# Will this change to a Trainium2 kernel pass its check?

The kernel runs 3 model parts in a row (granite350, mixerl, yuan) on the 8 cores of one Trainium2 chip. It is written with Tile and Bass and kept as a source tree under src/, which a build step joins into one file. The check builds it, runs it in the instruction-level simulator with the race detector on, and compares the outputs with a reference. The source before the change passes.

## The change

~~~diff
--- a/src/common/exchange.py
+++ b/src/common/exchange.py
@@ -17,6 +17,7 @@
         self.send(out[:], _flat(src[:], 1), rearrange="R p (S f) -> S p R f")
     def pair(self, out, src):
         sem = self._next()
+        out, src = (_flat(t, 1) for t in (out, src))
         for arm in self.tc.SwitchCoreId([mybir.EngineType.Pool], n=128):
             peer = get_cc_xor_peer_info(arm.logical % 128, 1)
             self.cc.remote_dma(out.bitcast(I32), src.bitcast(I32), remote_sem=sem, pid=peer.peer_pid, routing_id=peer.peer_routing_id, dma_engine_mask=peer.peer_dma_mask)
--- a/src/granite350/mixout.py
+++ b/src/granite350/mixout.py
@@ -1,4 +1,4 @@
-from src.common import norms, transpose
+from src.common import norms, transpose, warm
 from src.common.types import ALU, BF
 from src.granite350 import config as C
 from src.granite350 import mlp, plan
@@ -28,18 +28,19 @@
         out = ar.bank(6 + n).bitcast(BF)
         S.pe.wait(S.dve, rows[n])
         flips.append(transpose.blocks(S, nc, c.ident, [out[:, 128 * i : 128 * i + 128] for i in range(4)], [plan.tile(m.x1b[:], 4 * n + i) for i in range(4)]))
-    for e, x in enumerate((m.xe[:, 0], m.xl[:, 1])):
-        x = x.rearrange("p (t k) -> p k t", k=8)
+    ready = []
+    for e in (mlp.EARLY, mlp.LATE):
         for n in range(2):
             gain = k.g_m[:, 4 * n : 4 * n + 4].unsqueeze(2).broadcast_to((128, 4, 64))
             S.dve.wait(S.pe, flips[n])
             src = ar.bank(6 + n).bitcast(BF)[:, 0:512].rearrange("p (k t) -> p k t", k=4)[:, :, 64 * e : 64 * e + 64]
-            last = nc.vector.tensor_tensor(x[:, 4 * n : 4 * n + 4, :], src, gain, op=ALU.mult)
-        S.dve.mark(last)
-        S.leave(S.dve, (m.xe, m.xl)[e])
+            last = nc.vector.tensor_tensor(m.xs[e][:, 4 * n : 4 * n + 4, :], src, gain, op=ALU.mult)
+        ready.append(S.dve.mark(last))
+        S.leave(S.dve, m.xs[e])
         if e == 0:
             c.turn_rows(S, nc, ar.bank(3))
             fold.products(S, nc, k, 2)
+            warm.keep(S, nc, k, 0, 6)
     for n in range(2):
         half = slice(512 * n, 512 * n + 512)
         S.dve.mark(nc.vector.scalar_tensor_tensor(m.x1[:, half], ar.bank(4 + n), C.RESIDUAL, m.x[:, half], op0=ALU.mult, op1=ALU.add))
@@ -47,12 +48,18 @@
     S.act.wait(S.dve, rows[1])
     ss = norms.square_sum(S, nc, m.junk[:], m.x1b[:], k.ss2)
     S.pool.wait(S.act, ss)
-    S.act.wait(S.pool, norms.rsqrt(S, nc, k.r2, k.ss2, 1 / C.DIM, C.EPS, c.half[:]))
+    r2 = norms.rsqrt(S, nc, k.r2, k.ss2, 1 / C.DIM, C.EPS, c.half[:])
+    S.act.wait(S.dve, ready[0])
+    nc.scalar.copy(m.xT[0][:, :, 0:64], m.xs[0][:])
+    S.act.wait(S.pool, r2)
     for e in (mlp.EARLY, mlp.LATE):
         last = nc.scalar.copy(m.fo[mlp.rows(e, False), :], k.r2[mlp.rows(e, True), :])
     S.act.mark(last)
-    S.leave(S.act, m.fo, m.x1b, m.junk, m.small, m.mixT, ar.pairs[1])
-    S.leave(S.pe, m.mixT, m.x1b, *ar.pairs)
+    S.leave(S.act, m.fo)
+    S.act.wait(S.dve, ready[1])
+    S.act.mark(nc.scalar.copy(m.xT[1][:, :, 64:128], m.xs[1][:]))
+    S.leave(S.act, *m.xs, *m.xT, m.x1b, m.junk, m.small, m.mixT, ar.pairs[1])
+    S.leave(S.pe, m.mixT, m.x1b, c.ident, c.zeros, *ar.pairs)
     S.leave(S.dve, m.x, m.x1, m.x1b, m.small, c.cols, *ar.pairs)
     S.leave(S.pool, m.small, c.half)
 
--- a/src/granite350/mlp.py
+++ b/src/granite350/mlp.py
@@ -3,7 +3,7 @@
 from src.common.types import ACT, ALU, BF
 from src.granite350 import config as C
 EARLY, LATE = 0, 1
-BANKS = (dict(w_gate=(0, 1), w_up=(2, 3), flip=(4, 5), down=(6, 7)), dict(w_gate=(6, 7), w_up=(2, 3), flip=(1, 4), down=(6, 7)))
+BANKS = dict(w_gate=(0, 1), w_up=(2, 3), flip=(4, 5), down=(6, 7))
 def rows(e, own):
     a = 64 * (e if own else 1 - e)
     return slice(a, a + 64)
@@ -16,34 +16,35 @@
     S.leave(S.dve, fr, small)
 def factor(k, e):
     return k.g.small[:, 8 + e : 9 + e]
-def products(S, nc, k, e, name):
-    tile, marks = (k.g.xe, k.g.xl)[e], []
-    x = tile[:].rearrange("p h (r k) -> p k (h r)", k=8)
+def products(S, nc, k, e, name, ready=()):
+    x, marks = k.g.xT[e], []
     for h in range(2):
         w = k.stream.tiles[f"{name}{h}"]
+        if ready:
+            S.pe.wait(S.dve, ready[h])
         for n in range(2):
             pairs = [(x[:, 4 * h + i, :], w[:, i, 512 * n : 512 * n + 512]) for i in range(4)]
-            marks.append(accumulate(S, nc, k.arena.bank(BANKS[e][name][n]), pairs, first=h == 0, last=h == 1))
-    S.leave(S.pe, tile, *[k.stream.tiles[f"{name}{h}"] for h in range(2)], *[k.arena.pairs[b // 2] for b in BANKS[e][name][:1]])
+            marks.append(accumulate(S, nc, k.arena.bank(BANKS[name][n]), pairs, first=h == 0, last=h == 1))
+    S.leave(S.pe, x, *[k.stream.tiles[f"{name}{h}"] for h in range(2)], k.arena.pairs[BANKS[name][0] // 2])
     return marks[2:]
 def gate(S, nc, k, e, marks):
     done = []
     for n in range(2):
         S.act.wait(S.pe, marks[n])
-        done.append(S.act.mark(nc.scalar.activation(k.g.sg[n][:], k.arena.bank(BANKS[e]["w_gate"][n]), ACT.Silu, scale=factor(k, e))))
-    S.leave(S.act, k.g.small, *k.g.sg, k.arena.pairs[BANKS[e]["w_gate"][0] // 2])
+        done.append(S.act.mark(nc.scalar.activation(k.g.sg[n][:], k.arena.bank(BANKS["w_gate"][n]), ACT.Silu, scale=factor(k, e))))
+    S.leave(S.act, k.g.small, *k.g.sg, k.arena.pairs[BANKS["w_gate"][0] // 2])
     return done
 def up(S, nc, k, e, marks, gated):
     done = []
     for n in range(2):
         S.dve.wait(S.pe, marks[n])
         S.dve.wait(S.act, gated[n])
-        bank = k.arena.bank(BANKS[e]["w_up"][n])
+        bank = k.arena.bank(BANKS["w_up"][n])
         done.append(S.dve.mark(nc.vector.scalar_tensor_tensor(k.g.hid[n][:], bank, factor(k, e), k.g.sg[n][:], op0=ALU.mult, op1=ALU.mult)))
     return done
 def flip(S, nc, k, e, n, ready, line, copy):
     m = k.g
-    out = k.arena.bank(BANKS[e]["flip"][n]).bitcast(BF)
+    out = k.arena.bank(BANKS["flip"][n]).bitcast(BF)
     S.pe.wait(S.dve, ready)
     units = m.hid[n][:].rearrange("p (c i) -> p i c", i=4)
     t = transpose.blocks(S, nc, k.consts.ident, [out[:, 128 * i : 128 * i + 128] for i in range(4)], [units[:, i, :] for i in range(4)])
@@ -55,10 +56,10 @@
         if ready[f]:
             S.pe.wait(*ready[f])
         pairs = [(k.g.hidT[:, 2 * e + f, i, :], w[:, i, 512 * n : 512 * n + 512]) for i in range(4)]
-        mark = accumulate(S, nc, k.arena.bank(BANKS[e]["down"][n]), pairs, first=f == 0, last=f == 1)
+        mark = accumulate(S, nc, k.arena.bank(BANKS["down"][n]), pairs, first=f == 0, last=f == 1)
     return mark
 def evacuate(S, nc, k, e, n, mark):
-    m, half, bank = k.g, slice(512 * n, 512 * n + 512), k.arena.bank(BANKS[e]["down"][n])
+    m, half, bank = k.g, slice(512 * n, 512 * n + 512), k.arena.bank(BANKS["down"][n])
     own, other = rows(e, True), rows(e, False)
     S.act.wait(S.pe, mark)
     S.act.mark(nc.scalar.activation(m.part[other, half], bank[other, :], ACT.Copy, scale=C.RESIDUAL))
@@ -66,30 +67,39 @@
     S.dve.mark(nc.vector.scalar_tensor_tensor(m.x1[own, half], bank[own, :], C.RESIDUAL, m.x1[own, half], op0=ALU.mult, op1=ALU.add))
 def early(S, nc, k, fills):
     m, ar = k.g, k.arena
+    ready = [S.dve.mark(nc.vector.tensor_copy(m.xT[0][:, 4 * h : 4 * h + 4, 64:128], m.xr[0][:, 4 * h : 4 * h + 4, :])) for h in range(2)]
+    fills[0]()
     factors(S, nc, k)
-    marks = products(S, nc, k, EARLY, "w_gate")
+    S.act.mark(nc.scalar.copy(m.xT[1][:, :, 0:64], m.xr[1][:]))
+    S.leave(S.act, m.xT[1], m.xr[1])
+    marks = products(S, nc, k, EARLY, "w_gate", ready)
     S.act.wait(S.dve, k.factors_ready)
     gated = gate(S, nc, k, EARLY, marks)
-    fills[0]()
+    fills[1]()
     hid = up(S, nc, k, EARLY, products(S, nc, k, EARLY, "w_up"), gated)
     ready = [flip(S, nc, k, EARLY, n, hid[n], line, copy) for n, (line, copy) in enumerate(((S.act, nc.scalar.copy), (S.dve, nc.vector.tensor_copy)))]
-    fills[1]()
     for n in range(2):
         evacuate(S, nc, k, EARLY, n, down(S, nc, k, EARLY, n, ready))
     S.leave(S.pe, m.hidT, *m.hid, k.consts.ident, *[k.stream.tiles[f"w_down{h}"] for h in range(2)], *ar.pairs)
-    S.leave(S.dve, m.x1, m.hidT, *m.hid, *m.sg, m.small, *ar.pairs)
+    S.leave(S.dve, m.xT[0], m.xr[0], m.x1, m.hidT, *m.hid, *m.sg, m.small, *ar.pairs)
     S.leave(S.act, m.part, m.hidT, m.small, *ar.pairs)
-def late_hidden(S, nc, k):
+def late_gate(S, nc, k):
+    gate(S, nc, k, LATE, products(S, nc, k, LATE, "w_gate"))
+def late_up(S, nc, k):
     m, ar = k.g, k.arena
-    nc.scalar.preload_act_table(ACT.Silu)
-    gated = gate(S, nc, k, LATE, (0, 0))
-    nc.scalar.preload_act_table(ACT.Gelu_apprx_tanh)
-    hid = up(S, nc, k, LATE, products(S, nc, k, LATE, "w_up"), gated)
+    hid = up(S, nc, k, LATE, products(S, nc, k, LATE, "w_up"), (0, 0))
     for n in range(2):
         flip(S, nc, k, LATE, n, hid[n], S.act, nc.scalar.copy)
-    S.leave(S.pe, *m.hid, k.consts.ident, *ar.pairs[0:3])
+    S.leave(S.pe, *m.hid, k.consts.ident, ar.pairs[2])
     S.leave(S.dve, *m.hid, *m.sg, m.small, ar.pairs[1])
-    S.leave(S.act, m.hidT, ar.pairs[0], ar.pairs[2])
+    S.leave(S.act, m.hidT, ar.pairs[2])
+def late_down(S, nc, k):
+    m, ar = k.g, k.arena
+    for n in range(2):
+        evacuate(S, nc, k, LATE, n, down(S, nc, k, LATE, n))
+    S.leave(S.pe, m.hidT, *[k.stream.tiles[f"w_down{h}"] for h in range(2)], ar.pairs[3])
+    S.leave(S.act, m.part, ar.pairs[3])
+    S.leave(S.dve, m.x1, ar.pairs[3])
 def output(S, nc, k, e):
     m, own = k.g, rows(e, True)
     for n in range(2):
--- a/src/granite350/order.py
+++ b/src/granite350/order.py
@@ -24,17 +24,19 @@
     with k.beats.section("granite_own") as S:
         attention.run(S, nc, k)
         mixout.run(S, nc, k)
-        blank(S, nc, k, k.y.y0)
-    for out, src in ((g.xe[:, 1], g.xe[:, 0]), (g.xl[:, 0], g.xl[:, 1]), (g.fr[:], g.fo[:])):
-        ex.pair(out, src)
-    k.stream.batch("y_in3", behind=(g.xe, g.xl, g.fr))
-    def gated():
-        fold.run(S, nc, k, (0,))
-        blank(S, nc, k, *k.y.y2)
+    for out, src in ((g.xr[0], g.xs[0]), (g.xr[1], g.xs[1]), (g.fr, g.fo)):
+        ex.pair(out[:], src[:])
+    k.stream.batch("y_in3", behind=(*g.xr, g.fr))
+    def first():
+        mixer_fold.scale(S, nc, k)
+        S.pool.wait(S.dve, S.dve.n)
+        blank(S, nc, k.y.y0, *k.y.y2)
     with k.beats.section("granite_early") as S:
-        mixer_fold.scale(S, nc, k)
-        mlp.early(S, nc, k, (gated, lambda: fold.run(S, nc, k, (1,))))
+        mlp.early(S, nc, k, (first, lambda: fold.scale(S, nc, k, 0)))
     ex.pair(g.got[mlp.rows(mlp.EARLY, True), :], g.part[mlp.rows(mlp.EARLY, False), :])
+    with k.beats.section("granite_late_gate") as S:
+        mlp.late_gate(S, nc, k)
+    fold.section(k, 0, 1, scaled=True)
     with k.beats.section("granite_output") as S:
         mlp.output(S, nc, k, mlp.EARLY)
 
--- a/src/granite350/plan.py
+++ b/src/granite350/plan.py
@@ -27,10 +27,11 @@
         x1=at("rope_a", "x1", [128, 1024], F32),
         hidT=at("rope_b", "hidT", [128, 4, 4, 128]),
         x1b=at("qr", "x1b", [128, 1024]),
-        xe=ar.place("g_xe", [128, 2, 512], BF, RECV + 28736),
-        xl=ar.place("g_xl", [128, 2, 512], BF, RECV + 30784),
-        got=ar.place("g_got", [128, 1024], BF, RECV + 32832),
-        fr=ar.place("g_fr", [128, 1], F32, RECV + 34880),
+        xs=[at("xo", f"xs{e}", [128, 8, 64], at=1024 * e) for e in range(2)],
+        xr=[ar.place(f"g_xr{e}", [128, 8, 64], BF, RECV + 28736 + 1024 * e) for e in range(2)],
+        xT=[at("hT", "xT0", [128, 8, 128]), at("qT", "xT1", [128, 8, 128], at=2048)],
+        got=ar.place("g_got", [128, 1024], BF, RECV + 30784),
+        fr=ar.place("g_fr", [128, 1], F32, RECV + 32832),
         fo=at("small2", "fo", [128, 1], F32, 448),
         sg=[at("p", f"sg{i}", [128, 512], F32, 2048 * i) for i in range(2)],
         hid=[at("mixN", f"hid{i}", [128, 512], at=1024 * i) for i in range(2)],
--- a/src/mixerl/channels.py
+++ b/src/mixerl/channels.py
@@ -1,8 +1,8 @@
 from src.common import norms, transpose
 from src.common.matmul import accumulate
 from src.common.types import ACT, BF, F32
-from src.granite350 import mlp
 from src.mixerl import config as C
+from src.yuan import fold as yuan_fold
 NORM_BANKS = (4, 5, 0)
 def factors(S, nc, k):
     m, c = k.m, k.consts
@@ -52,19 +52,13 @@
 def first(S, nc, k):
     m, c, ar = k.m, k.consts, k.arena
     k.hT_ready = {}
-    late = [mlp.down(S, nc, k, mlp.LATE, n) for n in range(2)]
+    S.dve.wait(S.act, yuan_fold.scale(S, nc, k, 3))
     factors(S, nc, k)
     norm(S, nc, k, C.FIRST)
     up(S, nc, k, C.FIRST)
     S.pe.wait(S.act, k.gelu_done[0])
     norm(S, nc, k, C.LAST)
-    for n in range(2):
-        mlp.evacuate(S, nc, k, mlp.LATE, n, late[n])
-    S.leave(S.pe, k.g.hidT, *[k.stream.tiles[f"w_down{h}"] for h in range(2)])
-    S.leave(S.act, k.g.part)
-    S.leave(S.dve, k.g.x1)
-    S.pe.wait(S.act, S.act.n)
-    S.pe.wait(S.dve, S.dve.n)
+    yuan_fold.add(S, nc, k, 3)
     for j in C.FIRST:
         down(S, nc, k, j)
     k.gelu_done = []
--- a/src/mixerl/hand.py
+++ b/src/mixerl/hand.py
@@ -1,8 +1,10 @@
 from src.common import norms
+from src.common.types import ACT
 from src.granite350.config import EARLY
 from src.mixerl import config as C
 def run(S, nc, k):
     g, m, c = k.g, k.m, k.consts
+    nc.scalar.preload_act_table(ACT.Gelu_apprx_tanh)
     norms.layernorm(S, nc, m.hn[0:EARLY, :], g.y0[0:EARLY, :], m.small[0:EARLY, 0:16], C.EPS, c.half[0:EARLY, :])
     S.leave(S.dve, g.y0, m.hn, m.small)
     S.leave(S.pool, m.small, c.half)
--- a/src/mixerl/order.py
+++ b/src/mixerl/order.py
@@ -1,5 +1,4 @@
 from src.common import warm
-from src.common.types import ACT
 from src.granite350 import mlp
 from src.granite350.config import EARLY
 from src.mixerl import channels, hand, output, tokens
@@ -13,25 +12,24 @@
     with section("mixer_hand") as S:
         hand.run(S, nc, k)
     ex.send(m.ht[:], m.hn[0:EARLY, :], **own)
-    with section("granite_late_gate") as S:
-        mlp.products(S, nc, k, mlp.LATE, "w_gate")
+    with section("granite_late_up") as S:
+        mlp.late_up(S, nc, k)
         S.pool.mark(nc.gpsimd.tensor_copy(k.consts.ident32[:], k.consts.ident[:]))
         S.leave(S.pool, k.consts.ident, k.consts.ident32)
-        nc.scalar.preload_act_table(ACT.Gelu_apprx_tanh)
-    yuan_fold.section(k, 2, 4)
-    k.stream.batch("y_in4", behind=(m.xt, m.ht), sent=(m.hn,))
+    yuan_fold.section(k, 1, 2)
+    k.stream.batch("y_in5", behind=(m.xt, m.ht), sent=(m.hn,))
     with section("mixer_tokens") as S:
         tokens.run(S, nc, k)
     ex.gather_rows(m.x2full, m.x2b)
-    with section("granite_late_hidden") as S:
-        mlp.late_hidden(S, nc, k)
-    k.stream.batch("y_in7", behind=(m.x2full,), sent=(m.x2b,))
+    yuan_fold.section(k, 2, 3)
+    with section("granite_late_down") as S:
+        mlp.late_down(S, nc, k)
+    ex.pair(g.got[mlp.rows(mlp.LATE, True), :], g.part[mlp.rows(mlp.LATE, False), :])
+    k.stream.batch("y_down1", behind=(m.x2full,), sent=(m.x2b,))
     with section("mixer_channels") as S:
         channels.first(S, nc, k)
-    ex.pair(g.got[mlp.rows(mlp.LATE, True), :], g.part[mlp.rows(mlp.LATE, False), :])
     for j in C.FIRST:
         ex.scatter(m.got[j], m.part[j])
-    k.stream.batch("y_down1", behind=(m.x2full,))
     yuan_fold.section(k, 4, 6)
     with section("mixer_last") as S:
         channels.last(S, nc, k)
--- a/src/mixerl/tokens.py
+++ b/src/mixerl/tokens.py
@@ -1,7 +1,7 @@
 from src.common.types import ACT, ALU, F32
 def run(S, nc, k):
     m, ar = k.m, k.arena
-    places = [ar.bank(b)[:, 0:128] for b in (4, 5, 0)]
+    places = [ar.bank(b)[:, 0:128] for b in (4, 5, 6)]
     for src, vec, op in ((m.ht, k.g_t, ALU.mult), (m.h, k.b_t, ALU.add)):
         t = S.dve.settle(nc.vector.tensor_tensor(m.h[:], src[:], vec[:].unsqueeze(1).broadcast_to((128, 3, 128)), op=op))
     S.pe.wait(S.dve, t)
@@ -33,7 +33,7 @@
         last = nc.vector.scalar_tensor_tensor(m.x2[:, j, :], places[j], k.b_td[:, j : j + 1], m.xt[:, j, :], op0=ALU.add, op1=ALU.add)
     S.dve.settle(last)
     S.dve.mark(nc.vector.tensor_tensor(m.x2[:], m.x2[:], k.b_dn[:].unsqueeze(1).broadcast_to((128, 3, 128)), op=ALU.add))
-    S.leave(S.pe, w, m.h, m.gt, *ar.pairs[0:3])
+    S.leave(S.pe, w, m.h, m.gt, *ar.pairs)
     S.leave(S.act, m.gt, k.consts.cols, *ar.pairs[0:2])
-    S.leave(S.dve, m.ht, m.h, m.xt, m.x2, k.consts.cols, k.g_t, k.b_t, k.b_dn, ar.pairs[0], ar.pairs[2])
+    S.leave(S.dve, m.ht, m.h, m.xt, m.x2, k.consts.cols, k.g_t, k.b_t, k.b_dn, *ar.pairs[2:4])
 
--- a/src/results.py
+++ b/src/results.py
@@ -1,9 +1,8 @@
 from src.yuan.config import UNITS
-def blank(S, nc, k, *tiles):
+def blank(S, nc, *tiles):
     for t in tiles:
-        out = t[:].rearrange("p c f -> p (c f)").rearrange("p (n f) -> p n f", f=128)
-        S.act.mark(nc.scalar.copy(out, k.consts.zeros[:, 0:128].unsqueeze(1).broadcast_to(out.shape)))
-        S.leave(S.act, t, k.consts.zeros)
+        S.pool.mark(nc.gpsimd.memset(t[:], 0.0))
+        S.leave(S.pool, t)
 def store(k, outs):
     g, m, y, start = k.g, k.m, k.y, k.nc.sync.dma_start
     for j in range(2):
--- a/src/setup.py
+++ b/src/setup.py
@@ -31,15 +31,16 @@
     granite_plan.loads(k.stream, k.w)
     mixer_plan.loads(k.stream, mw, "m_up")
     granite_plan.loads_down(k.stream, k.w)
+    yuan_plan.loads_in(k.stream, yw, range(0, 2))
     mixer_plan.loads(k.stream, mw, "m_tok")
-    yuan_plan.loads_in(k.stream, yw, range(0, 4))
+    yuan_plan.loads_in(k.stream, yw, range(2, 4))
     mixer_plan.loads(k.stream, mw, "m_down")
     yuan_plan.loads_in(k.stream, yw, range(4, 8))
     yuan_plan.loads_down(k.stream, yw)
     k.beats = Beats(tc)
     k.sems = {n: tc.alloc_semaphore(f"in_{n}") for n in ("x", "cos", "sin", "gains", "late", "rows", *k.rows)}
     g, m, y = k.g, k.m, k.y
-    buffers = [g.kall, g.vall, g.xe, g.xl, g.fr, g.got, m.xt, m.ht, m.x2full, *m.got, *m.y1, *y.got, y.y0, *y.y2]
+    buffers = [g.kall, g.vall, *g.xr, g.fr, g.got, m.xt, m.ht, m.x2full, *m.got, *m.y1, *y.got, y.y0, *y.y2]
     stack.enter_context(tc.manual_schedule())
     k.ex = Exchange(tc, stack, buffers, 26)
     return k
--- a/src/yuan/fold.py
+++ b/src/yuan/fold.py
@@ -1,14 +1,22 @@
 from src.common.types import ACT, ALU
 def run(S, nc, k, blocks):
     for i in blocks:
-        w = k.stream.tiles[f"y_in{i}"]
-        second = w[:, 2:4, :].rearrange("p a n -> p (a n)")
-        first = w[:, 0:2, :].rearrange("p a n -> p (a n)")
-        S.dve.wait(S.act, S.act.mark(nc.scalar.activation(second, second, ACT.Copy, scale=k.g_y[:, 8 + i : 9 + i])))
-        S.dve.mark(nc.vector.scalar_tensor_tensor(first, first, k.g_y[:, i : i + 1], second, op0=ALU.mult, op1=ALU.add))
-        S.leave(S.act, w, k.consts.cols)
-        S.leave(S.dve, w, k.consts.cols)
-def section(k, a, b):
+        S.dve.wait(S.act, scale(S, nc, k, i))
+        add(S, nc, k, i)
+def _halves(k, i):
+    w = k.stream.tiles[f"y_in{i}"]
+    return w, *(w[:, a : a + 2, :].rearrange("p a n -> p (a n)") for a in (0, 2))
+def scale(S, nc, k, i):
+    w, _, second = _halves(k, i)
+    done = S.act.mark(nc.scalar.activation(second, second, ACT.Copy, scale=k.g_y[:, 8 + i : 9 + i]))
+    S.leave(S.act, w, k.consts.cols)
+    return done
+def add(S, nc, k, i):
+    w, first, second = _halves(k, i)
+    S.dve.mark(nc.vector.scalar_tensor_tensor(first, first, k.g_y[:, i : i + 1], second, op0=ALU.mult, op1=ALU.add))
+    S.leave(S.dve, w, k.consts.cols)
+def section(k, a, b, scaled=False):
     with k.beats.section(f"yuan_fold{a}") as S:
-        run(S, k.nc, k, range(a, b))
+        for i in range(a, b):
+            add(S, k.nc, k, i) if scaled else run(S, k.nc, k, (i,))
 
~~~

## Review

The diff moves the Granite exchange tiles, the yuan weight batches, the fold order and the blanking of output tiles. Which files does src/ hold, so that placement, streams, sections and exchanges can be located?

~~~text
$ wc -l src/*
    1 src/NAME
  206 src/build.py
   41 src/common/arena.py
   50 src/common/consts.py
   41 src/common/exchange.py
    5 src/common/matmul.py
   20 src/common/norms.py
    7 src/common/reduce.py
   38 src/common/section.py
   35 src/common/stream.py
    4 src/common/transpose.py
    5 src/common/types.py
   11 src/common/warm.py
   52 src/granite350/attention.py
    7 src/granite350/config.py
   70 src/granite350/front.py
   24 src/granite350/keys.py
   57 src/granite350/mixout.py
   99 src/granite350/mlp.py
   39 src/granite350/order.py
   66 src/granite350/plan.py
   56 src/granite350/probs.py
   52 src/granite350/query.py
   13 src/granite350/rope.py
   28 src/granite350/scores.py
   11 src/main.py
   82 src/mixerl/channels.py
    5 src/mixerl/config.py
   20 src/mixerl/fold.py
    8 src/mixerl/hand.py
   52 src/mixerl/order.py
    7 src/mixerl/output.py
   39 src/mixerl/plan.py
   38 src/mixerl/tokens.py
   20 src/results.py
   12 src/schedule.py
   45 src/setup.py
    5 src/yuan/config.py
   13 src/yuan/fold.py
   71 src/yuan/hidden.py
   34 src/yuan/norm.py
   24 src/yuan/order.py
    8 src/yuan/output.py
   40 src/yuan/plan.py
 1561 total
~~~

The listing showed the sizes of the files, with src/granite350/plan.py at 66 lines as the place of the Granite tiles. In which cells do x, hT, qT, mixN and the rope tiles lie, and at which offsets do the RECV tiles lie?

~~~text
$ cat -n src/granite350/plan.py | sed -n '1,66p'
1	from types import SimpleNamespace
2	from src.common.arena import RECV
3	from src.common.types import BF, F32
4	ORDER = "(h p k) -> p h k"
5	def tensors(ar):
6	    def at(cell, name, shape, dtype=BF, at=0):
7	        return ar.cell(cell, "g_" + name, shape, dtype, at)
8	    return SimpleNamespace(
9	        x=at("x", "x", [128, 1024]),
10	        y0=at("y0", "y0", [128, 1024]),
11	        hT=at("hT", "hT", [128, 8, 128]),
12	        rope_a=at("rope_a", "rope_a", [128, 1024], F32),
13	        rope_b=at("rope_b", "rope_b", [128, 1024], F32),
14	        kr=at("kr", "kr", [128, 256]),
15	        v=at("v", "v", [128, 256]),
16	        qr=at("qr", "qr", [128, 1024]),
17	        vx=at("vx", "vx", [128, 8, 4, 65]),
18	        kT=at("kT", "kT", [128, 4, 8, 128]),
19	        kTp=ar.place("g_kTp", [128, 4, 6, 128], BF, RECV + 36928),
20	        qT=at("qT", "qT", [128, 4, 8, 4, 16]),
21	        p=[at("p", f"p{i}", [128, 512], at=1024 * i) for i in range(4)],
22	        mixT=at("mixT", "mixT", [128, 2, 4, 128]),
23	        mixN=at("mixN", "mixN", [128, 2, 4, 2, 64]),
24	        small=at("small", "small", [128, 64], F32),
25	        mrow=at("small", "mrow", [128, 16], at=256),
26	        junk0=at("mixT", "junk0", [128, 1024]),
27	        x1=at("rope_a", "x1", [128, 1024], F32),
28	        hidT=at("rope_b", "hidT", [128, 4, 4, 128]),
29	        x1b=at("qr", "x1b", [128, 1024]),
30	        xe=ar.place("g_xe", [128, 2, 512], BF, RECV + 28736),
31	        xl=ar.place("g_xl", [128, 2, 512], BF, RECV + 30784),
32	        got=ar.place("g_got", [128, 1024], BF, RECV + 32832),
33	        fr=ar.place("g_fr", [128, 1], F32, RECV + 34880),
34	        fo=at("small2", "fo", [128, 1], F32, 448),
35	        sg=[at("p", f"sg{i}", [128, 512], F32, 2048 * i) for i in range(2)],
36	        hid=[at("mixN", f"hid{i}", [128, 512], at=1024 * i) for i in range(2)],
37	        junk=at("qT", "junk", [128, 1024]),
38	        part=at("xs", "part", [128, 1024]),
39	        kall=ar.place("g_kall", [128, 8, 256], BF, RECV),
40	        vall=ar.place("g_vall", [128, 8, 256], BF, RECV + 4096),
41	    )
42	def tile(x, t):
43	    return x.rearrange("p (h c k) -> p h k c", h=2, k=4)[:, t // 4, t % 4, :]
44	def loads(stream, w):
45	    def rows(name, h, cols=slice(0, 1024)):
46	        return w[name].rearrange("(h p k) n -> p h k n", h=2, k=4)[:, h, :, cols]
47	    def narrow(name):
48	        part = (w[name].rearrange("(h p k) n -> p h (k n)", h=2, k=4), lambda t: t[:].rearrange("p (h k) n -> p h (k n)", h=2))
49	        stream.add(name, [128, 8, 256], [part])
50	    def queries(n):
51	        parts = [(rows("w_q", h, slice(512 * n, 512 * n + 512)), lambda t, h=h: t[:, 4 * h : 4 * h + 4, :]) for h in range(2)]
52	        stream.add(f"w_q{n}", [128, 8, 512], parts)
53	    narrow("w_k")
54	    queries(0)
55	    narrow("w_v")
56	    queries(1)
57	    wo = w["w_o"].rearrange("(kp kv g e) n -> kp kv e g n", kp=2, kv=2, g=4)
58	    for kp in range(2):
59	        stream.add(f"w_o{kp}", [128, 4, 1024], [(wo[kp, kv], lambda t, kv=kv: t[64 * kv : 64 * kv + 64]) for kv in range(2)])
60	    for name in ("w_gate", "w_up"):
61	        for h in range(2):
62	            stream.add(f"{name}{h}", [128, 4, 1024], [(rows(name, h), lambda t: t[:])])
63	def loads_down(stream, w):
64	    down = w["w_down"].rearrange("(f p k) n -> f p k n", f=2, k=4)
65	    for f in range(2):
66	        stream.add(f"w_down{f}", [128, 4, 1024], [(down[f], lambda t: t[:])])
~~~

The listing gave src/common/section.py at 38 lines, which likely defines wait, mark, leave and settle. What does leave register for the next section?

~~~text
$ cat -n src/common/section.py | sed -n '1,38p'
1	class Line:
2	    def __init__(self, eng, sem):
3	        self.eng, self.sem, self.n, self.met = eng, sem, 0, {}
4	    def mark(self, inst):
5	        inst.then_inc(self.sem, 1)
6	        self.n += 1
7	        return self.n
8	    def settle(self, inst):
9	        self.wait(self, self.mark(inst))
10	        return self.n
11	    def wait(self, line, n):
12	        if n > self.met.get(line, 0):
13	            self.eng.wait_ge(line.sem, n)
14	            self.met[line] = n
15	class Section:
16	    def __init__(self, tc, sems, name):
17	        self.tc, self.name, self.done = tc, name, {}
18	        nc = tc.nc
19	        self.pe, self.act, self.dve, self.pool = (Line(e, s) for e, s in zip((nc.tensor, nc.scalar, nc.vector, nc.gpsimd), sems))
20	    def __enter__(self):
21	        self.body = self.tc.tile_critical(name=self.name, done=self.done)
22	        self.body.__enter__()
23	        return self
24	    def __exit__(self, *exc):
25	        for line in (self.pe, self.act, self.dve, self.pool):
26	            if line.n:
27	                self.done.setdefault((line.sem, line.n), [])
28	        return self.body.__exit__(*exc)
29	    def leave(self, line, *tensors):
30	        if line.n:
31	            self.done.setdefault((line.sem, line.n), []).extend(t[:] for t in tensors)
32	class Beats:
33	    def __init__(self, tc):
34	        self.tc, self.k = tc, 0
35	        self.sets = [[tc.alloc_semaphore(f"{e}{i}") for e in ("pe", "act", "dve", "pool")] for i in range(2)]
36	    def section(self, name):
37	        self.k += 1
38	        return Section(self.tc, self.sets[self.k % 2], name)
~~~

Those lines gave two alternating sets of section semaphores; Section.leave files tiles under (semaphore, count). In which order does src/mixerl/order.py run its sections, batches and exchanges around the late Granite half?

~~~text
$ cat -n src/mixerl/order.py | sed -n '1,52p'
1	from src.common import warm
2	from src.common.types import ACT
3	from src.granite350 import mlp
4	from src.granite350.config import EARLY
5	from src.mixerl import channels, hand, output, tokens
6	from src.mixerl import config as C
7	from src.yuan import fold as yuan_fold
8	from src.yuan import hidden as yuan_hidden
9	def run(k):
10	    nc, g, m, ex, section = k.nc, k.g, k.m, k.ex, k.beats.section
11	    own = dict(rearrange="R (j i) (S f) -> S (i R) j f", sizes={"i": 16})
12	    ex.send(m.xt[:], g.y0[0:EARLY, :], **own)
13	    with section("mixer_hand") as S:
14	        hand.run(S, nc, k)
15	    ex.send(m.ht[:], m.hn[0:EARLY, :], **own)
16	    with section("granite_late_gate") as S:
17	        mlp.products(S, nc, k, mlp.LATE, "w_gate")
18	        S.pool.mark(nc.gpsimd.tensor_copy(k.consts.ident32[:], k.consts.ident[:]))
19	        S.leave(S.pool, k.consts.ident, k.consts.ident32)
20	        nc.scalar.preload_act_table(ACT.Gelu_apprx_tanh)
21	    yuan_fold.section(k, 2, 4)
22	    k.stream.batch("y_in4", behind=(m.xt, m.ht), sent=(m.hn,))
23	    with section("mixer_tokens") as S:
24	        tokens.run(S, nc, k)
25	    ex.gather_rows(m.x2full, m.x2b)
26	    with section("granite_late_hidden") as S:
27	        mlp.late_hidden(S, nc, k)
28	    k.stream.batch("y_in7", behind=(m.x2full,), sent=(m.x2b,))
29	    with section("mixer_channels") as S:
30	        channels.first(S, nc, k)
31	    ex.pair(g.got[mlp.rows(mlp.LATE, True), :], g.part[mlp.rows(mlp.LATE, False), :])
32	    for j in C.FIRST:
33	        ex.scatter(m.got[j], m.part[j])
34	    k.stream.batch("y_down1", behind=(m.x2full,))
35	    yuan_fold.section(k, 4, 6)
36	    with section("mixer_last") as S:
37	        channels.last(S, nc, k)
38	    warm.waiting(k, 7, 8)
39	    with section("granite_late_output") as S:
40	        mlp.output(S, nc, k, mlp.LATE)
41	    for j in C.FIRST:
42	        with section(f"mixer_output{j}") as S:
43	            output.run(S, nc, k, j)
44	    ex.gather_rows(m.y1[0], m.y1o[0])
45	    with section("yuan_pad") as S:
46	        yuan_hidden.pad_weights(S, nc, k)
47	    k.stream.batch("y_down2", behind=(m.got[0], m.got[1]))
48	    with section("mixer_down2") as S:
49	        channels.down(S, nc, k, 2)
50	    ex.scatter(m.got[2], m.part[2])
51	    yuan_fold.section(k, 6, 8)
52	    warm.waiting(k, 7, 20)
~~~

The blank of y0 moves from ACT in granite_own to Pool in granite_early. Where do the yuan tiles lie?

~~~text
$ cat -n src/yuan/plan.py | sed -n '1,40p'
1	from types import SimpleNamespace
2	from src.common.arena import RECV
3	from src.common.types import BF, F32
4	from src.yuan import config as C
5	def tensors(ar):
6	    def at(cell, name, shape, dtype=BF, at=0):
7	        return ar.cell(cell, "y_" + name, shape, dtype, at)
8	    def recv(at, name, shape):
9	        return ar.place("y_" + name, shape, BF, RECV + at)
10	    return SimpleNamespace(
11	        yT=at("rope_b", "yT", [128, 8, 256]),
12	        rt=at("qr", "rt", [128, 2, 128], F32),
13	        rb=at("qr", "rb", [128, 256], F32, 1024),
14	        junk=[at("xs", "junk0", [128, 1024]), at("xo", "junk1", [128, 1024])],
15	        hid=at("vx", "hid", [128, 6, 256]),
16	        tg=[at("mixT", f"tg{i}", [128, 256], F32, 1024 * i) for i in range(2)],
17	        tu=[at("mixN", f"tu{i}", [128, 256], F32, 1024 * i) for i in range(2)],
18	        sg=[at("x", f"sg{i}", [128, 256], F32, 1024 * i) for i in range(2)],
19	        part=[at("kT", f"part{i}", [128, 1024], at=2048 * i) for i in range(4)],
20	        out=[at("vx", f"out{i}", [128, 128], at=3072 + 256 * i) for i in range(4)],
21	        small=at("small", "small", [128, 8], F32),
22	        got=[recv(28736 + 2048 * i, f"got{i}", [128, 8, 128]) for i in range(4)],
23	        y0=recv(36928, "y0all", [128, 7, 1024]),
24	        y2=[recv(2048 * i, f"y2all{i}", [128, 7, 128]) for i in range(4)],
25	    )
26	def loads_in(stream, w, blocks):
27	    for i in blocks:
28	        parts = []
29	        for half in range(2):
30	            for q, name in enumerate(("w_gate", "w_up")):
31	                row = C.HALF * half + 128 * i
32	                parts.append((w[name][row : row + 128, :], lambda t, n=2 * half + q: t[:, n, :]))
33	        stream.add(f"y_in{i}", [128, 4, C.OWN], parts)
34	def loads_down(stream, w):
35	    for i in range(3):
36	        parts = []
37	        for q in range(2):
38	            a, n = C.HID[2 * i + q]
39	            parts.append((w["w_down"][a : a + n, :], lambda t, q=q, n=n: t[0:n, q, :]))
40	        stream.add(f"y_down{i}", [128, 2, C.DIM], parts, slot=(11, 12, 10)[i])
~~~

The blank of y0 lies over RECV plus 36928, the place of g_kTp. The hazards are section waits without done entries, PSUM banks, lost Pool or PE waits, g_got now on y got1, and the warm bank. What does channels.py wait on before down?

~~~text
$ cat -n src/mixerl/channels.py | sed -n '1,80p'
1	from src.common import norms, transpose
2	from src.common.matmul import accumulate
3	from src.common.types import ACT, BF, F32
4	from src.granite350 import mlp
5	from src.mixerl import config as C
6	NORM_BANKS = (4, 5, 0)
7	def factors(S, nc, k):
8	    m, c = k.m, k.consts
9	    for j in range(C.TILES):
10	        last = nc.vector.bn_aggr(m.small[:, 16 * j : 16 * j + 2], m.x2full[:, :, 384 + 12 * j : 396 + 12 * j].bitcast(F32))
11	    S.pool.wait(S.dve, S.dve.mark(last))
12	    var = m.small[:, 0 : 16 * C.TILES].rearrange("p (j s) -> p j s", s=16)[:, :, 1]
13	    S.dve.wait(S.pool, norms.rsqrt(S, nc, var, var, 1.0, C.EPS, c.half[:].broadcast_to((128, C.TILES))))
14	def norm(S, nc, k, tiles):
15	    m, c, ar = k.m, k.consts, k.arena
16	    for j in tiles:
17	        src = m.x2full[:, :, 128 * j : 128 * j + 128]
18	        h = S.dve.mark(norms.apply(nc, m.hj[j][:].rearrange("p (c f) -> p c f", c=8), src, m.small[:, 16 * j : 16 * j + 2]))
19	        S.pe.wait(S.dve, h)
20	        out = ar.bank(NORM_BANKS[j]).bitcast(BF)
21	        cols = m.hj[j][:].rearrange("p (q i) -> p i q", i=8)
22	        t = transpose.blocks(S, nc, c.ident, [out[:, 128 * i : 128 * i + 128] for i in range(8)], [cols[:, i, :] for i in range(8)])
23	        line, copy = ((S.act, nc.scalar.copy), (S.dve, nc.vector.tensor_copy))[j > 0]
24	        line.wait(S.pe, t)
25	        k.hT_ready[j] = (line, line.mark(copy(m.hT[:, :, 128 * j : 128 * j + 128], out.rearrange("p (i t) -> p i t", i=8))))
26	def up(S, nc, k, group):
27	    m, ar = k.m, k.arena
28	    w = k.stream.tiles["m_up"]
29	    for j in group:
30	        S.pe.wait(*k.hT_ready[j])
31	    cols = slice(128 * group[0], 128 * group[-1] + 128)
32	    k.gelu_done = []
33	    for n in range(4):
34	        out = ar.bank(n)[:, 0 : 128 * len(group)]
35	        t = accumulate(S, nc, out, [(w[:, i, 128 * n : 128 * n + 128], m.hT[:, i, cols]) for i in range(8)])
36	        S.act.wait(S.pe, t)
37	        k.gelu_done.append(S.act.mark(nc.scalar.activation(m.gc[:, n, cols], out, ACT.Gelu_apprx_tanh, bias=m.b_up[:, n : n + 1])))
38	def down(S, nc, k, j):
39	    m, ar = k.m, k.arena
40	    w = k.stream.tiles["m_down"]
41	    for mark in k.gelu_done:
42	        S.pe.wait(S.act, mark)
43	    for n in range(2):
44	        out = ar.bank(4 + 2 * (j % 2) + n)
45	        t = accumulate(S, nc, out, [(m.gc[:, q, 128 * j : 128 * j + 128], w[:, q, 512 * n : 512 * n + 512]) for q in range(4)])
46	        line, copy = ((S.act, nc.scalar.copy), (S.dve, nc.vector.tensor_copy))[n]
47	        line.wait(S.pe, t)
48	        line.mark(copy(m.part[j][:, 4 * n : 4 * n + 4, :], out.rearrange("p (c f) -> p c f", c=4)))
49	    S.leave(S.pe, m.gc, w, ar.pairs[2 + j % 2])
50	    S.leave(S.act, m.part[j], ar.pairs[2 + j % 2])
51	    S.leave(S.dve, m.part[j], ar.pairs[2 + j % 2])
52	def first(S, nc, k):
53	    m, c, ar = k.m, k.consts, k.arena
54	    k.hT_ready = {}
55	    late = [mlp.down(S, nc, k, mlp.LATE, n) for n in range(2)]
56	    factors(S, nc, k)
57	    norm(S, nc, k, C.FIRST)
58	    up(S, nc, k, C.FIRST)
59	    S.pe.wait(S.act, k.gelu_done[0])
60	    norm(S, nc, k, C.LAST)
61	    for n in range(2):
62	        mlp.evacuate(S, nc, k, mlp.LATE, n, late[n])
63	    S.leave(S.pe, k.g.hidT, *[k.stream.tiles[f"w_down{h}"] for h in range(2)])
64	    S.leave(S.act, k.g.part)
65	    S.leave(S.dve, k.g.x1)
66	    S.pe.wait(S.act, S.act.n)
67	    S.pe.wait(S.dve, S.dve.n)
68	    for j in C.FIRST:
69	        down(S, nc, k, j)
70	    k.gelu_done = []
71	    S.leave(S.pe, m.hT, c.ident, k.stream.tiles["m_up"], *ar.pairs[0:2], *m.hj)
72	    S.leave(S.act, m.hT, m.gc, m.b_up, *ar.pairs[0:2])
73	    S.leave(S.dve, m.x2full, m.hT, m.small, *ar.pairs[0:2], *m.hj)
74	    S.leave(S.pool, m.small, c.half)
75	def last(S, nc, k):
76	    m, ar = k.m, k.arena
77	    k.hT_ready = {j: (S.act, 0) for j in C.LAST}
78	    up(S, nc, k, C.LAST)
79	    k.gelu_done = []
80	    nc.scalar.preload_act_table(ACT.Silu)
~~~

channels.py showed that down(0) and down(1) use banks 4 to 7 and that up waits on both hT_ready marks, so the dropped PE waits look covered. The Granite plan puts hT, qT and xo cells to new use, and mixout.py writes those tiles first. Which engines and banks does mixout.py use around the flips, the square sum and the leave lines?

~~~text
$ cat -n src/granite350/mixout.py | sed -n '1,57p'
1	from src.common import norms, transpose
2	from src.common.types import ALU, BF
3	from src.granite350 import config as C
4	from src.granite350 import mlp, plan
5	from src.granite350.attention import flip
6	from src.mixerl import fold
7	def run(S, nc, k):
8	    m, c, ar, st = k.g, k.consts, k.arena, k.attn
9	    S.pe.wait(S.act, st.exp_done[19])
10	    done = []
11	    for kp, n in ((0, 0), (1, None), (0, 1), (1, 0), (1, 1)):
12	        if n is None:
13	            flip(S, nc, k, 1)
14	            continue
15	        for mark in st.mix_ready[kp]:
16	            S.pe.wait(*mark)
17	        wo = k.stream.tiles[f"w_o{kp}"]
18	        for g in range(4):
19	            last = nc.tensor.matmul(ar.bank(4 + n), lhsT=m.mixT[:, kp, g, :], rhs=wo[:, g, 512 * n : 512 * n + 512], start=kp + g == 0, stop=kp == 1 and g == 3)
20	        done += [S.pe.mark(last)] * kp
21	    S.leave(S.pe, *[k.stream.tiles[f"w_o{n}"] for n in range(2)])
22	    rows, flips = [], []
23	    for n in range(2):
24	        half = slice(512 * n, 512 * n + 512)
25	        S.dve.wait(S.pe, done[n])
26	        rows.append(S.dve.mark(nc.vector.scalar_tensor_tensor(m.x1b[:, half], ar.bank(4 + n), C.RESIDUAL, m.x[:, half], op0=ALU.mult, op1=ALU.add)))
27	    for n in range(2):
28	        out = ar.bank(6 + n).bitcast(BF)
29	        S.pe.wait(S.dve, rows[n])
30	        flips.append(transpose.blocks(S, nc, c.ident, [out[:, 128 * i : 128 * i + 128] for i in range(4)], [plan.tile(m.x1b[:], 4 * n + i) for i in range(4)]))
31	    for e, x in enumerate((m.xe[:, 0], m.xl[:, 1])):
32	        x = x.rearrange("p (t k) -> p k t", k=8)
33	        for n in range(2):
34	            gain = k.g_m[:, 4 * n : 4 * n + 4].unsqueeze(2).broadcast_to((128, 4, 64))
35	            S.dve.wait(S.pe, flips[n])
36	            src = ar.bank(6 + n).bitcast(BF)[:, 0:512].rearrange("p (k t) -> p k t", k=4)[:, :, 64 * e : 64 * e + 64]
37	            last = nc.vector.tensor_tensor(x[:, 4 * n : 4 * n + 4, :], src, gain, op=ALU.mult)
38	        S.dve.mark(last)
39	        S.leave(S.dve, (m.xe, m.xl)[e])
40	        if e == 0:
41	            c.turn_rows(S, nc, ar.bank(3))
42	            fold.products(S, nc, k, 2)
43	    for n in range(2):
44	        half = slice(512 * n, 512 * n + 512)
45	        S.dve.mark(nc.vector.scalar_tensor_tensor(m.x1[:, half], ar.bank(4 + n), C.RESIDUAL, m.x[:, half], op0=ALU.mult, op1=ALU.add))
46	    fold.bias(S, nc, k, 2)
47	    S.act.wait(S.dve, rows[1])
48	    ss = norms.square_sum(S, nc, m.junk[:], m.x1b[:], k.ss2)
49	    S.pool.wait(S.act, ss)
50	    S.act.wait(S.pool, norms.rsqrt(S, nc, k.r2, k.ss2, 1 / C.DIM, C.EPS, c.half[:]))
51	    for e in (mlp.EARLY, mlp.LATE):
52	        last = nc.scalar.copy(m.fo[mlp.rows(e, False), :], k.r2[mlp.rows(e, True), :])
53	    S.act.mark(last)
54	    S.leave(S.act, m.fo, m.x1b, m.junk, m.small, m.mixT, ar.pairs[1])
55	    S.leave(S.pe, m.mixT, m.x1b, *ar.pairs)
56	    S.leave(S.dve, m.x, m.x1, m.x1b, m.small, c.cols, *ar.pairs)
57	    S.leave(S.pool, m.small, c.half)
~~~

The diff adds warm.keep with arguments 0 and 6 in mixout.py after the transposes into banks 6 and 7. Which bank does keep write, and with which tiles and waits?

~~~text
$ cat -n src/common/warm.py | sed -n '1,11p'
1	def keep(S, nc, k, bank, count):
2	    for _ in range(count):
3	        nc.tensor.matmul(k.arena.bank(bank)[:, 0:256], lhsT=k.consts.ident[:], rhs=k.consts.zeros[:], start=True, stop=True)
4	def beat(S, nc, k, bank, count):
5	    keep(S, nc, k, bank, count)
6	    c = k.consts
7	    S.pe.mark(nc.tensor.matmul(k.arena.bank(bank)[:, 0:128], lhsT=c.ident[:], rhs=c.ident[:], start=True, stop=True))
8	    S.leave(S.pe, c.ident, c.zeros, k.arena.pairs[bank // 2])
9	def waiting(k, bank, count):
10	    with k.beats.section(f"warm{k.beats.k}") as S:
11	        beat(S, k.nc, k, bank, count)
~~~

warm.keep in warm.py lines 1 to 3 carries no mark, so its six matmuls follow the last PE mark of granite_own. mixout.py line 9 waits exp_done[19] and lines 15 to 16 wait mix_ready before the projections. Which engine reads bank 0 in attention.py, and do its waits cover bank 0 before keep writes it?

~~~text
$ cat -n src/granite350/attention.py | sed -n '1,52p'
1	from src.common import transpose, warm
2	from src.common.types import ACT, BF
3	from src.granite350 import keys, probs, query, scores
4	def run(S, nc, k):
5	    m, c, ar, st = k.g, k.consts, k.arena, k.attn
6	    first, second, empty = keys.turn(S, nc, k, 0, 4)
7	    st.ready[0], st.ready[1] = [first], [second]
8	    warm.keep(S, nc, k, 6, 6)
9	    st.vx_ready = keys.values(S, nc, k)
10	    for t, zeros in zip(scores.ORDER, (0, 5, 3, 4)):
11	        scores.unit(S, nc, k, 0, t)
12	        warm.keep(S, nc, k, 6, zeros)
13	    S.pe.wait(*empty)
14	    scores.rows(S, nc, k, 0)
15	    nothing = lambda: None
16	    for kv in range(4):
17	        u = [lambda t=t: scores.unit(S, nc, k, kv + 1, t) for t in scores.ORDER]
18	        rows = lambda: scores.rows(S, nc, k, kv + 1)
19	        between = [
20	            [nothing, u[0], u[1], lambda: (u[2](), u[3]()), lambda: project(S, nc, k), rows],
21	            [nothing, nothing, lambda: turn(S, nc, k), u[0], u[1], lambda: (u[2](), u[3](), rows())],
22	            [nothing, u[0], u[1], u[2], u[3], rows],
23	            [nothing, lambda: flip(S, nc, k, 0), nothing, nothing, nothing, nothing],
24	        ][kv]
25	        probs.head(S, nc, k, kv, between)
26	    nc.scalar.preload_act_table(ACT.Silu)
27	    S.leave(S.pe, m.hT, k.stream.tiles["w_q1"], m.kall, m.kT, m.kTp, m.qT, m.mrow, m.vx, m.qr, m.mixN, c.ident, c.zeros, *m.p)
28	    S.leave(S.act, m.kT, m.qT, *m.p)
29	    S.leave(S.dve, m.kT, m.kTp, m.qT, m.mrow, m.mixN, m.mixT, m.small, m.rope_a, m.rope_b, k.cos, k.sin)
30	    S.leave(S.pool, m.kT, m.kTp, m.qr, m.rope_a, m.rope_b)
31	def project(S, nc, k):
32	    st = k.attn
33	    st.bank_free[1], st.rotated = query.second(S, nc, k, 7)
34	def turn(S, nc, k):
35	    st = k.attn
36	    S.pe.wait(S.dve, st.max_done[7])
37	    first, second, empty = keys.turn(S, nc, k, 1, 0)
38	    turned = [query.turn(S, nc, k, kv, kv, st.rotated) for kv in (2, 3)]
39	    st.ready[2], st.ready[3] = [first, empty, *turned], [second]
40	def flip(S, nc, k, kp):
41	    m, c, st = k.g, k.consts, k.attn
42	    S.pe.wait(S.dve, st.max_done[15])
43	    S.pe.wait(S.dve, st.normed[2 * kp + 1])
44	    marks = []
45	    for half, (line, copy) in enumerate(((S.act, nc.scalar.copy), (S.dve, nc.vector.tensor_copy))):
46	        bank = k.arena.bank(2 * kp + half).bitcast(BF)
47	        srcs = [m.mixN[:, kp, t].rearrange("p a e -> p (a e)") for t in (2 * half, 2 * half + 1)]
48	        line.wait(S.pe, transpose.blocks(S, nc, c.ident, [bank[:, 0:128], bank[:, 128:256]], srcs))
49	        src = bank[:, 0:256].rearrange("p (j g i) -> p g j i", j=4, g=4)
50	        out = m.mixT[:, kp].rearrange("p g (j i) -> p g j i", j=8)[:, :, 4 * half : 4 * half + 4, :]
51	        marks.append((line, line.mark(copy(out, src))))
52	    st.mix_ready[kp] = marks
~~~

attention.py lines 27 to 30 leave kTp for PE, DVE and Pool, and kall for PE, which closes part of the blank question. attention.py line 51 copies bank 0, named on line 46, through ACT, and line 52 stores the mark in mix_ready, so keep into bank 0 meets the ACT read covered by mix_ready. g_got moves onto the bytes of y got1. Which engine reads g_got and x1 in output?

~~~text
$ cat -n src/granite350/mlp.py | sed -n '79,99p'
79	    S.leave(S.pe, m.hidT, *m.hid, k.consts.ident, *[k.stream.tiles[f"w_down{h}"] for h in range(2)], *ar.pairs)
80	    S.leave(S.dve, m.x1, m.hidT, *m.hid, *m.sg, m.small, *ar.pairs)
81	    S.leave(S.act, m.part, m.hidT, m.small, *ar.pairs)
82	def late_hidden(S, nc, k):
83	    m, ar = k.g, k.arena
84	    nc.scalar.preload_act_table(ACT.Silu)
85	    gated = gate(S, nc, k, LATE, (0, 0))
86	    nc.scalar.preload_act_table(ACT.Gelu_apprx_tanh)
87	    hid = up(S, nc, k, LATE, products(S, nc, k, LATE, "w_up"), gated)
88	    for n in range(2):
89	        flip(S, nc, k, LATE, n, hid[n], S.act, nc.scalar.copy)
90	    S.leave(S.pe, *m.hid, k.consts.ident, *ar.pairs[0:3])
91	    S.leave(S.dve, *m.hid, *m.sg, m.small, ar.pairs[1])
92	    S.leave(S.act, m.hidT, ar.pairs[0], ar.pairs[2])
93	def output(S, nc, k, e):
94	    m, own = k.g, rows(e, True)
95	    for n in range(2):
96	        half = slice(512 * n, 512 * n + 512)
97	        last = nc.vector.tensor_tensor(m.y0[own, half], m.got[own, half], m.x1[own, half], op=ALU.add)
98	    S.dve.settle(last)
99	    S.leave(S.dve, m.y0, m.got, m.x1)
~~~

mlp.py line 97 reads g_got on DVE. Pool memsets y0 and y2 in early. In what order does the last phase in src/yuan/order.py gather and scatter?

~~~text
$ cat -n src/yuan/order.py | sed -n '1,24p'
1	from src.mixerl import output as mixer_output
2	from src.yuan import config as C
3	from src.yuan import hidden, norm, output
4	def run(k):
5	    nc, m, y, ex, section = k.nc, k.m, k.y, k.ex, k.beats.section
6	    with section("yuan_hidden") as S:
7	        norm.turn(S, nc, k)
8	        hidden.run(S, nc, k)
9	        S.pe.wait(S.dve, k.hid_done[3])
10	        mixer_output.run(S, nc, k, 2, bank=0)
11	        for h in range(2):
12	            hidden.down(S, nc, k, 0, h, first=True)
13	    ex.gather(y.y0[:], k.g.y0[:])
14	    for i, (t, h) in enumerate(C.UNITS):
15	        if t:
16	            with section(f"yuan_down{h}") as S:
17	                hidden.down(S, nc, k, t, h)
18	        ex.scatter(y.got[i], y.part[i])
19	        if i == 1:
20	            ex.gather_rows(m.y1[1], m.y1o[1])
21	    for i in range(len(C.UNITS)):
22	        with section(f"yuan_output{i}") as S:
23	            output.run(S, nc, k, i)
24	        ex.gather(y.y2[i][:], y.out[i][:])
~~~

yuan/order.py lines 13 to 24 show y0 and y2 received after yuan_hidden. Does DVE also write the tile y1o[0] in src/mixerl/output.py?

~~~text
$ cat -n src/mixerl/output.py | sed -n '1,7p'
1	from src.common import reduce
2	def run(S, nc, k, j, bank=6):
3	    m, c, ar = k.m, k.consts, k.arena
4	    out = m.y1o[0][:, j, :] if j < 2 else m.y1o[1][:]
5	    reduce.run(S, nc, c.ident, ar.bank(bank)[:, 0:128], [m.got[j][:, q, :] for q in range(8)], m.x2[:, j, :], out)
6	    S.leave(S.pe, m.got[j], c.ident, ar.pairs[bank // 2])
7	    S.leave(S.dve, m.x2, m.y1o[j // 2], ar.pairs[bank // 2])
~~~

output.py line 7 leaves y1o[0] for DVE, which likely writes it through reduce.run, after mlp.output's DVE read of g_got. Left open: reduce.run was not opened and keep has no PE mark. Does the changed kernel pass with these risks?

## Verdict

1. The change splits g_xe and g_xl into xs, xr and xT, splits the late half over sections of its own, puts it on the banks of the early half, reorders the stream, and blanks on Pool.
2. Shared bytes: xs lies in xo; xT1 starts at qT + 2048, after the 2048-byte junk. Its ACT write follows ready[1], whose DVE work waits on the PE flips. xT, sg and hidT are listed in done.
3. Blank: y0 lies on kTp and y2 on kall and vall. attention.py lines 27-30 list kTp and kall; y0 and y2 are received in yuan/order.py lines 13 and 24.
4. channels.first loses two PE waits. down(0) and down(1) use banks 4-7; up waits on hT_ready for 4 and 5, late_down lists pair 3, and gelu_done guards gc.
5. Tokens' bank 6 is covered by the wider leaves; late banks by pairs 0-3.
6. g_got meets y got1. y1o[0] is listed for DVE after the g_got read; reduce.run was not opened.
7. Weightiest: warm.keep in bank 0 has no later PE mark in granite_own. mix_ready covers the earlier ACT read; PE itself writes bank 0 next in early, and ACT waits on that. Program order likely suffices.

Forecast: passes.

## The check

~~~text
tile_stack_granite350_mixerl_yuan.py: 42 modules, 1421 lines
Relative error of output 0 in the simulator: 1.542e-03
Relative error of output 1 in the simulator: 3.785e-03
Relative error of output 2 in the simulator: 4.892e-03
1 passed
~~~

## What the pass rests on

The changed kernel passed: the relative errors are 1.542e-03, 3.785e-03 and 4.892e-03, and no race was reported. The wait of PE on the two DVE marks in products is new, and a critical body gets no waits from Tile between its instructions. What does the check report when just that wait is gone?

In granite_early DVE copies the received xr[0] into columns 64 to 127 of xT[0], and products reads all 128 columns on PE. In this section, opened with done=, Tile holds the PE read back for conflicting work traced before the section, but not for the copy in the same body, which the wait on ready[h] alone guards. Without it PE waits for such things as the ACT write of granite_own and the gate weights, but not for the copy, while DVE still waits for the peer's data. PE should then read columns whose bytes were last written through g_hT in the same cell, which the read check should refuse.

~~~diff
--- a/src/granite350/mlp.py
+++ b/src/granite350/mlp.py
@@ -21,7 +21,7 @@
     for h in range(2):
         w = k.stream.tiles[f"{name}{h}"]
         if ready:
-            S.pe.wait(S.dve, ready[h])
+            pass
         for n in range(2):
             pairs = [(x[:, 4 * h + i, :], w[:, i, 512 * n : 512 * n + 512]) for i in range(4)]
             marks.append(accumulate(S, nc, k.arena.bank(BANKS[name][n]), pairs, first=h == 0, last=h == 1))
~~~

Bad read: the build should pass, and in the run a PE matmul of products in mlp.py should be refused because columns 64 to 127 of g_xT0 still hold bytes written through g_hT.

~~~text
tile_stack_granite350_mixerl_yuan.py: 42 modules, 1421 lines
E   concourse.bass_interp.WorkerFailure: Worker process crashed during simulation: 1 (exit code 1), 2 (exit code 1), 3 (exit code 1), 4 (exit code 1), 5 (exit code 1), 6 (exit code 1), 7 (exit code 1), 8 (exit code 1)
E   Worker 1 raised RuntimeError: Attempt to read data for sbuf tensor timed_kernel/g_xT0_122 (id: 35) accessed memory that's potentially conflicting with
E     - timed_kernel/g_hT_96 (debug: Some(OpDebugInfo(OpDebugInfoData { op_name: None, tensorizer_id: None, filename: Some("tile_stack_granite350_mixerl_yuan.py"), lineno: Some(56), bass_funcname: Some("common_arena__Arena.place"), kernel_name: Some("test_tile_stack_granite350_mixerl_yuan:timed_kernel"), 
E    [len(self.mem_ids) = 144]
E   caused by RuntimeError: in instruction I-1459: OpDebugInfo(OpDebugInfoData { op_name: None, tensorizer_id: None, filename: Some("tile_stack_granite350_mixerl_yuan.py"), lineno: Some(553), bass_funcname: Some("common_matmul__accumulate"), kernel_name: Some("test_tile_stack_granite350_mixerl_yuan:timed_kernel"), 
E   (The other workers' errors are in this exception's `raised`, and on stderr.)
1 failed
~~~

## Why

In granite_early, DVE copies the received g_xr0 into columns 64 to 127 of g_xT0, and products in src/granite350/mlp.py makes PE wait on the two DVE marks before its w_gate matmuls read all 128 columns. With that wait the changed kernel passed; with it alone removed, worker 1 stopped in accumulate, because its read of g_xT0 met memory potentially conflicting with g_hT, which lies in the same cell. The runs do not isolate the other parts of the change, such as the stream order, the PSUM banks, the Pool memsets or the unmarked matmuls of warm.keep.

In flip, before and after the change, a PE wait on the DVE mark stood before PE read hid; in products such a wait stood in the version that passed, and the run without it failed.

Read before the verdict: src/granite350/plan.py:1-66, src/common/section.py:1-38, src/mixerl/order.py:1-52, src/yuan/plan.py:1-40, src/mixerl/channels.py:1-80, src/granite350/mixout.py:1-57, src/common/warm.py:1-11, src/granite350/attention.py:1-52, src/granite350/mlp.py:79-99, src/yuan/order.py:1-24, src/mixerl/output.py:1-7.
